# Will this change to a Trainium2 kernel pass its check?

The kernel runs 3 model parts in a row (bertl, mixerl, mpt1b) on the 8 cores of one Trainium2 chip. It is written with Tile and Bass and kept as a source tree under src/, which a build step joins into one file. The check builds it, runs it in the instruction-level simulator with the race detector on, and compares the outputs with a reference. The source before the change passes.

## The change

~~~diff
--- a/src/bertl/attention.py
+++ b/src/bertl/attention.py
@@ -5,6 +5,9 @@
     yield from inproj.queries_keys(k, b)
     yield from inproj.values(k, b)
 def _uses(k, s, names, pairs):
+    names = names + [n for n in sorted(k.used, key=str) if isinstance(n, str)]
+    pairs = sorted({*pairs, *(n for n in k.used if not isinstance(n, str))})
+    k.used.clear()
     for line in (s.pe, s.act, s.dve):
         if line.n:
             s.ends(line.last(), *(k.a[n] for n in names), *(k.a.pairs[i] for i in pairs))
@@ -17,19 +20,22 @@
 def head(k, b):
     names = [f"x{j}" for j in range(5 * b, 5 * b + 5)] + [f"xT{b}", "ident", "wq", "wk", "wv", "cols0", "q", "kk", "v", "bv"]
     with Section(k, f"head{b}") as s:
-        other = iter(())
-        if b:
+        if b == 0:
+            for j in range(5):
+                inproj.flip_tile(k, j)
+            columns_early(k)
+            run(_qkv(k, 0))
+        else:
             other = scores.both(k, 0, ((0, 4), (4, 1)))
+            for j in range(5, 10):
+                inproj.flip_tile(k, j, dve=False)
+                run(other, 1)
+            weave(inproj.queries_keys(k, 1), other, 2)
+            weave(inproj.values(k, 1), other, 1)
+            run(other)
             names += ["part", "row"]
-        for j in range(5 * b, 5 * b + 5):
-            inproj.flip_tile(k, j)
-            if j == 1:
-                columns_early(k)
-            run(other, 2)
-        weave(_qkv(k, b), other)
-        run(other)
         _uses(k, s, names + (["nm"] if b else ["vecs0"]), range(4))
-NAMES = ["q", "kk", "v", "row", "p0", "p1", "p2", "ones"]
+NAMES = ["q", "kk", "v", "row", "ones"]
 NORM = ["ls", "rec"]
 def block0(k):
     with Section(k, "block0") as s:
@@ -37,15 +43,15 @@
         weave(probs.mixed(k, 0, 0, 3, k.a["mixA"], 0), other)
         weave(probs.mixed(k, 0, 3, 2, k.a["mixA"], 3), other)
         run(other)
-        _uses(k, s, NAMES + NORM + ["nm", "part", "ident", "mixA"], range(4))
+        _uses(k, s, NAMES + NORM + ["nm", "part", "ident", "mixA"], [2, 3])
 def tile5(k):
     with Section(k, "tile5") as s:
         run(probs.mixed(k, 1, 0, 1, k.a["mixA"], 5))
-        _uses(k, s, NAMES + NORM + ["mixA"], range(3))
-def group_b(k, steps, last):
+        _uses(k, s, NAMES + NORM + ["mixA"], [2])
+def group_b(k, steps):
     if k.mix_b is None:
         k.mix_b = probs.mixed(k, 1, 1, 4, k.a["mixB"], 0)
     with Section(k, "group_b") as s:
-        run(k.mix_b, None if last else steps)
-        _uses(k, s, NAMES + (NORM + ["mixB"] if last else []), range(3))
+        run(k.mix_b, steps)
+        _uses(k, s, NAMES + ([] if steps else NORM + ["mixB"]), [2])
 
--- a/src/bertl/inproj.py
+++ b/src/bertl/inproj.py
@@ -1,6 +1,6 @@
 from src.bertl.config import COL
 from src.common.ctx import ACT, ALU
-def flip_tile(k, j):
+def flip_tile(k, j, dve=True):
     nc, a, s = k.nc, k.a, k.s
     x, out = a[f"x{j}"], a[f"xT{j // 5}"]
     c = slice(j % 5 * 128, (j % 5 + 1) * 128)
@@ -14,7 +14,7 @@
             mm = nc.tensor.matmul(bank[:, n * 128 : (n + 1) * 128], lhsT=x[:, f::8], rhs=a["ident"][:], start=True, stop=True)
         full = s.pe.mark(mm)
         src, dst = bank.rearrange("p (n t) -> p n t", n=4), out[:, 4 * half : 4 * half + 4, c]
-        if half:
+        if half and dve:
             s.dve.wait(full)
             k.free[i] = s.dve.mark(nc.vector.tensor_copy(out=dst, in_=src))
         else:
--- a/src/bertl/plan.py
+++ b/src/bertl/plan.py
@@ -2,16 +2,25 @@
 PLAN = {
     "part": (4384, (128, 10, 2, 2), F32, 0, 1),
     "bv": (4544, (128, 128), BF, 0, 0),
-    "wo": (34816, (128, 8, 1024), BF, 0, 2),
-    "wu": (51200, (128, 8, 512), BF, 0, 2),
-    "wd": (59392, (128, 4, 1024), BF, 0, 2),
-    "recvA": (86016, (128, 8, 96), BF, 0, 2),
-    "recvB": (87552, (128, 8, 64), BF, 0, 2),
-    "allxA0": (88576, (128, 8, 8, 48), BF, 0, 1),
-    "allxA1": (94720, (128, 8, 8, 48), BF, 0, 1),
-    "allxB": (100864, (128, 8, 8, 64), BF, 0, 2),
+    "wo": (34816, (128, 8, 1024), BF, 0, 1),
+    "hi": (34816, (96, 1024), BF, 2, 3),
+    "lo": (36864, (96, 1024), BF, 2, 3),
+    "hidB": (38912, (128, 4, 4, 128), BF, 3, 4),
+    "wu": (51200, (128, 8, 512), BF, 0, 3),
+    "wd": (59392, (128, 4, 1024), BF, 0, 4),
+    "recvA": (86016, (128, 8, 96), BF, 0, 1),
+    "recvB": (87552, (128, 8, 64), BF, 0, 1),
+    "y0B": (86016, (64, 1024), BF, 4, 4),
+    "allxA0": (88576, (128, 8, 8, 48), BF, 0, 2),
+    "allxA1": (94720, (128, 8, 8, 48), BF, 0, 2),
+    "allxB": (100864, (128, 8, 8, 64), BF, 1, 3),
     "xT0": (129536, (128, 8, 640), BF, 0, 0),
     "xT1": (139776, (128, 8, 640), BF, 0, 0),
+    "s": (133632, (128, 1024), F32, 1, 2),
+    "t": (137728, (128, 1024), F32, 1, 4),
+    "s2": (141824, (128, 1024), F32, 1, 4),
+    "x1TA": (145920, (128, 2, 8, 48), BF, 1, 1),
+    "t2": (145920, (128, 1024), F32, 2, 4),
     "wq": (150016, (128, 8, 128), BF, 0, 0),
     "wk": (152064, (128, 8, 128), BF, 0, 0),
     "wv": (154112, (128, 8, 128), BF, 0, 0),
@@ -23,39 +32,31 @@
     "p0": (168960, (128, 2, 512), BF, 0, 1),
     "p1": (171008, (128, 2, 512), BF, 0, 1),
     "p2": (173056, (128, 2, 512), BF, 0, 1),
+    "p3": (150016, (128, 2, 512), BF, 1, 1),
     "ls": (175104, (128, 512), F32, 0, 1),
     "rec": (177152, (128, 512), F32, 0, 1),
     "mixA": (179200, (128, 8, 96), BF, 0, 1),
     "mixB": (180736, (128, 8, 64), BF, 0, 1),
-    "s": (133632, (128, 1024), F32, 1, 3),
-    "t": (137728, (128, 1024), F32, 1, 3),
-    "s2": (141824, (128, 1024), F32, 1, 3),
-    "t2": (145920, (128, 1024), F32, 1, 3),
-    "hi": (150016, (96, 1024), BF, 1, 2),
-    "lo": (152064, (96, 1024), BF, 1, 2),
-    "x1TA": (154112, (128, 2, 8, 48), BF, 1, 1),
-    "hidB": (156160, (128, 4, 4, 128), BF, 2, 2),
-    "y0B": (176640, (64, 1024), BF, 2, 2),
     "xbA": (183808, (96, 1024), F32, 0, 1),
     "xbB": (187904, (64, 1024), F32, 0, 1),
     "xoA": (192000, (96, 1024), BF, 0, 0),
     "xoB": (194048, (64, 1024), BF, 0, 0),
+    "nrmB": (192000, (64, 1024), BF, 1, 2),
     "nrmA": (196096, (96, 1024), BF, 1, 1),
     "r_bab": (198144, (96, 1024), F32, 0, 2),
-    "x1TB": (202240, (128, 8, 64), BF, 1, 1),
-    "hidA0": (203264, (128, 4, 3, 128), BF, 1, 1),
-    "hidA1": (206336, (128, 4, 3, 128), BF, 1, 1),
-    "y0A": (209408, (96, 1024), BF, 1, 3),
+    "x1TB": (202240, (128, 8, 64), BF, 2, 2),
+    "hidA0": (203264, (128, 4, 3, 128), BF, 2, 2),
+    "hidA1": (206336, (128, 4, 3, 128), BF, 2, 2),
+    "y0A": (209408, (96, 1024), BF, 2, 4),
 }
-PLAN["nrmB"] = (192000, (64, 1024), BF, 1, 1)
 for _i, _n in enumerate(("bo", "ga", "ba", "gm", "bm", "bd")):
-    PLAN["r_" + _n] = (67584 + 2048 * _i, (96, 1024), BF, 0, 3 if _n in ("gm", "bm") else 2)
+    PLAN["r_" + _n] = (67584 + 2048 * _i, (96, 1024), BF, 0, 4 if _n in ("gm", "bm") else 2)
 for _j in range(10):
     PLAN[f"x{_j}"] = (109056 + 2048 * _j, (128, 1024), BF, 0, 0)
 for _j in range(6):
-    PLAN[f"part{_j}"] = (109056 + 2048 * _j, (128, 1024), BF, 1, 2)
-    PLAN[f"rp{_j}"] = (121344 + 2048 * _j, (128, 1024), BF, 1, 2)
+    PLAN[f"part{_j}"] = (109056 + 2048 * _j, (128, 1024), BF, 2, 3)
+    PLAN[f"rp{_j}"] = (121344 + 2048 * _j, (128, 1024), BF, 1, 3)
 for _j in range(4):
-    PLAN[f"part{6 + _j}"] = (160256 + 2048 * _j, (128, 1024), BF, 2, 2)
-    PLAN[f"rp{6 + _j}"] = (168448 + 2048 * _j, (128, 1024), BF, 2, 2)
+    PLAN[f"part{6 + _j}"] = (43008 + 2048 * _j, (128, 1024), BF, 3, 4)
+    PLAN[f"rp{6 + _j}"] = (100864 + 2048 * _j, (128, 1024), BF, 4, 4)
 
--- a/src/bertl/probs.py
+++ b/src/bertl/probs.py
@@ -1,11 +1,12 @@
 from src.common.ctx import ACT, ALU
+LAG = 2
 def mixed(k, b, t0, n, mix, m0):
     nc, a = k.nc, k.a
     w = n * 128
     cols = slice((5 * b + t0) * 128, (5 * b + t0 + n) * 128)
     av, su = a.bank(4)[:, :w], a.bank(5)[:, :w]
     steps = []
-    for r in range(6):
+    for r in range(5 + LAG):
         s = k.s
         if r < 5:
             i = k.pair_turn = (k.pair_turn + 1) % 2
@@ -18,19 +19,21 @@
             for h in range(2):
                 one = slice(64 * h, 64 * h + 1)
                 mm = nc.tensor.matmul(pair[:, h, :w], lhsT=a["ones"][one, :], rhs=a["row"][one, cols], start=False, stop=True)
-            slot = k.p_turn = (k.p_turn + 1) % 3
+            slot = k.p_turn = (k.p_turn + 1) % 4
+            k.used |= {f"p{slot}", i}
             s.act.wait(s.pe.mark(mm), k.p_free[slot])
             e = s.act.mark(nc.scalar.activation(out=a[f"p{slot}"][:, :, :w], in_=pair[:, :, :w], func=ACT.Exp, scale=0.125))
             k.free[2 * i] = k.free[2 * i + 1] = e
             steps.append((e, slot))
-        if r > 0:
-            e, slot = steps[r - 1]
+        if r >= LAG:
+            e, slot = steps[r - LAG]
             p = a[f"p{slot}"]
+            k.used.add(f"p{slot}")
             s.pe.wait(e, k.free[4], k.free[5], k.v_ready[b])
-            for out, lhsT in ((av, a["v"][:, 5 * b + r - 1, :]), (su, a["ones"][:])):
+            for out, lhsT in ((av, a["v"][:, 5 * b + r - LAG, :]), (su, a["ones"][:])):
                 for h in range(2):
                     hp = slice(64 * h, 64 * h + 64)
-                    mm = nc.tensor.matmul(out[hp], lhsT=lhsT[:, hp], rhs=p[:, h, :w], start=r == 1, stop=r == 5)
+                    mm = nc.tensor.matmul(out[hp], lhsT=lhsT[:, hp], rhs=p[:, h, :w], start=r == LAG, stop=r == 4 + LAG)
             k.p_free[slot] = s.pe.mark(mm)
         yield
     s = k.s
--- a/src/common/ctx.py
+++ b/src/common/ctx.py
@@ -11,7 +11,8 @@
         self.a = self.sems = self.stream = self.pid = self.s = None
         self.free = [None] * 8
         self.turns = self.pair_turn = self.p_turn = self.unit = 0
-        self.p_free = [None] * 3
+        self.p_free = [None] * 4
+        self.used = set()
         self.xt_ready, self.qk_ready, self.v_ready, self.row_ready = {}, {}, {}, {}
         self.mix_b = None
 
--- a/src/common/plan.py
+++ b/src/common/plan.py
@@ -1,15 +1,15 @@
 from src.common.ctx import BF, F32
 PLAN = {
-    "ident": (0, (128, 128), BF, 0, 4),
-    "ones": (256, (128, 128), BF, 0, 4),
-    "selA": (1024, (128, 6, 96), BF, 0, 4),
-    "selB": (2176, (128, 4, 64), BF, 0, 4),
-    "s16": (2688, (128, 16), BF, 0, 4),
+    "ident": (0, (128, 128), BF, 0, 5),
+    "ones": (256, (128, 128), BF, 0, 5),
+    "selA": (1024, (128, 6, 96), BF, 0, 5),
+    "selB": (2176, (128, 4, 64), BF, 0, 5),
+    "s16": (2688, (128, 16), BF, 0, 5),
     "vecs0": (2816, (22, 128), BF, 0, 0),
-    "vecs1": (3072, (46, 128), BF, 0, 1),
-    "cols0": (3328, (128, 22), F32, 0, 2),
-    "cols1": (3424, (128, 46), F32, 0, 4),
+    "vecs1": (3072, (46, 128), BF, 0, 2),
+    "cols0": (3328, (128, 22), F32, 0, 3),
+    "cols1": (3424, (128, 46), F32, 0, 5),
 }
 for _i in range(8):
-    PLAN[f"ln{_i}"] = (3616 + 96 * _i, (128, 24), F32, 0, 4)
+    PLAN[f"ln{_i}"] = (3616 + 96 * _i, (128, 24), F32, 0, 5)
 
--- a/src/common/stream.py
+++ b/src/common/stream.py
@@ -1,4 +1,4 @@
-HEAD, BODY = 12, 3
+HEAD, BODY = 12, 4
 class Stream:
     def __init__(self, k):
         self.k, self.n, self.ring = k, 0, None
@@ -16,11 +16,21 @@
             for out, src in parts:
                 (queue or k.nc.sync).dma_start(out=out, in_=src).then_inc(sem, 16)
     def weight(self, tensor, src, c0=0):
+        k, ring = self.k, self.rings[self.ring]
         kt, m = tensor.shape[1], tensor.shape[2]
         rows = src[:, c0 : c0 + m].rearrange("(k p) m -> p k m", p=128)
-        step = max(1, 1024 // m)
-        for i in range(0, kt, step):
-            self.load(tensor, [(tensor[:, i : i + step, :], rows[:, i : i + step, :])])
+        step, at, counts = max(1, 1024 // m), self.turns[self.ring], [0] * len(ring)
+        self.n += 1
+        done = {}
+        with k.tc.tile_critical(name=f"load{self.n}", done=done):
+            for n, i in enumerate(range(0, kt, step)):
+                r = (at + n) % len(ring)
+                if counts[r]:
+                    k.nc.sync.wait_ge(ring[r], counts[r])
+                k.nc.sync.dma_start(out=tensor[:, i : i + step, :], in_=rows[:, i : i + step, :]).then_inc(ring[r], 16)
+                counts[r] += 16
+            done.update({(ring[r], c): [tensor[:]] for r, c in enumerate(counts) if c})
+        self.turns[self.ring] = at + n + 1
     def row(self, tensor, src):
         self.load(tensor, [(tensor[:], src[:].unsqueeze(0).broadcast_to(list(tensor.shape)))])
 
--- a/src/mixerl/plan.py
+++ b/src/mixerl/plan.py
@@ -1,27 +1,27 @@
 from src.common.ctx import BF, F32
 PLAN = {
-    "wtu": (6144, (128, 6, 512), BF, 0, 3),
-    "wtd": (12288, (128, 4, 768), BF, 0, 3),
-    "cwu": (18432, (128, 8, 512), BF, 0, 3),
-    "cwd": (26624, (128, 4, 1024), BF, 0, 3),
-    "r_gt": (79872, (96, 1024), BF, 0, 3),
-    "r_bt": (81920, (96, 1024), BF, 0, 3),
-    "r_bcd": (83968, (96, 1024), BF, 0, 3),
-    "h": (183808, (96, 1024), BF, 2, 2),
-    "ht": (185856, (128, 6, 128), BF, 2, 2),
-    "h1": (187392, (128, 4, 128), BF, 2, 2),
-    "o2": (188416, (128, 6, 128), BF, 2, 2),
-    "ot": (189952, (96, 1024), BF, 2, 2),
-    "x1m": (192000, (96, 1024), F32, 2, 3),
-    "n1": (196096, (96, 1024), BF, 2, 3),
-    "n1T": (203264, (128, 2, 8, 48), BF, 2, 3),
-    "alln0": (88576, (128, 8, 8, 48), BF, 2, 3),
-    "alln1": (94720, (128, 8, 8, 48), BF, 2, 3),
-    "mhid0": (109056, (128, 4, 3, 128), BF, 3, 3),
-    "mhid1": (112128, (128, 4, 3, 128), BF, 3, 3),
-    "y1": (204800, (96, 1024), BF, 3, 4),
+    "wtu": (6144, (128, 6, 512), BF, 0, 4),
+    "wtd": (12288, (128, 4, 768), BF, 0, 4),
+    "cwu": (18432, (128, 8, 512), BF, 0, 4),
+    "cwd": (26624, (128, 4, 1024), BF, 0, 4),
+    "r_gt": (79872, (96, 1024), BF, 0, 4),
+    "r_bt": (81920, (96, 1024), BF, 0, 4),
+    "r_bcd": (83968, (96, 1024), BF, 0, 4),
+    "h": (183808, (96, 1024), BF, 3, 3),
+    "ht": (185856, (128, 6, 128), BF, 2, 3),
+    "h1": (187392, (128, 4, 128), BF, 3, 3),
+    "o2": (188416, (128, 6, 128), BF, 3, 3),
+    "ot": (189952, (96, 1024), BF, 2, 3),
+    "x1m": (192000, (96, 1024), F32, 3, 4),
+    "n1": (196096, (96, 1024), BF, 3, 4),
+    "n1T": (203264, (128, 2, 8, 48), BF, 3, 4),
+    "alln0": (88576, (128, 8, 8, 48), BF, 3, 4),
+    "alln1": (94720, (128, 8, 8, 48), BF, 3, 4),
+    "mhid0": (109056, (128, 4, 3, 128), BF, 4, 4),
+    "mhid1": (112128, (128, 4, 3, 128), BF, 4, 4),
+    "y1": (204800, (96, 1024), BF, 4, 5),
 }
-for _j, _at in enumerate((67584, 69632, 71680, 77824, 131584, 86016)):
-    PLAN[f"mpart{_j}"] = (115200 + 2048 * _j, (128, 1024), BF, 3, 3)
-    PLAN[f"mrp{_j}"] = (_at, (128, 1024), BF, 3, 3)
+for _j, _at in enumerate((67584, 69632, 71680, 77824, 133632, 135680)):
+    PLAN[f"mpart{_j}"] = (115200 + 2048 * _j, (128, 1024), BF, 4, 4)
+    PLAN[f"mrp{_j}"] = (_at, (128, 1024), BF, 3, 4)
 
--- a/src/mpt1b/plan.py
+++ b/src/mpt1b/plan.py
@@ -1,17 +1,17 @@
 from src.common.ctx import BF, F32
 PLAN = {
-    "palln": (127488, (128, 8, 8, 32), BF, 3, 4),
-    "phT": (88576, (128, 16, 256), BF, 4, 4),
-    "phid": (96768, (128, 8, 2, 128), BF, 4, 4),
-    "pn": (117248, (96, 1024), BF, 4, 4),
-    "pnT": (119296, (128, 8, 32), BF, 4, 4),
+    "palln": (127488, (128, 8, 8, 32), BF, 4, 5),
+    "phT": (88576, (128, 16, 256), BF, 5, 5),
+    "phid": (96768, (128, 8, 2, 128), BF, 5, 5),
+    "pn": (117248, (96, 1024), BF, 5, 5),
+    "pnT": (119296, (128, 8, 32), BF, 5, 5),
 }
 for _i in range(4):
-    PLAN[f"pwd{_i}"] = (34816 + 8192 * _i, (128, 8, 512), BF, 3, 4)
+    PLAN[f"pwd{_i}"] = (34816 + 8192 * _i, (128, 8, 512), BF, 5, 5)
 for _i in range(2):
-    PLAN[f"pwu{_i}"] = (150016 + 16384 * _i, (128, 16, 512), BF, 3, 4)
+    PLAN[f"pwu{_i}"] = (150016 + 16384 * _i, (128, 16, 512), BF, 2, 5)
 for _i in range(8):
-    PLAN[f"prp{_i}"] = (100864 + 1024 * _i, (128, 512), BF, 3, 4)
-    PLAN[f"ppart{_i}"] = (109056 + 1024 * _i, (128, 512), BF, 4, 4)
-    PLAN[f"y2_{_i}"] = (67584 + 1024 * _i, (16, 512), BF, 4, 4)
+    PLAN[f"prp{_i}"] = (100864 + 1024 * _i, (128, 512), BF, 5, 5)
+    PLAN[f"ppart{_i}"] = (109056 + 1024 * _i, (128, 512), BF, 5, 5)
+    PLAN[f"y2_{_i}"] = (67584 + 1024 * _i, (16, 512), BF, 5, 5)
 
--- a/src/schedule.py
+++ b/src/schedule.py
@@ -19,7 +19,8 @@
     k = Ctx(tc, ins, outs)
     k.a = Arena(tc.nc, plan_of([plan.PLAN, bertl_plan.PLAN, mixerl_plan.PLAN, mpt1b_plan.PLAN]))
     k.sems, k.stream = Sems(tc), stream.Stream(k)
-    k.every = [tc.nc.dram_tensor(f"every{i}", list(o.shape), BF) for i, o in enumerate(outs)]
+    k.every = [tc.nc.dram_tensor(f"every{i}", list(o.shape), BF) for i, o in enumerate(outs[:2])]
+    k.pieces = [tc.nc.dram_tensor(f"piece{i}", [128, 512], BF) for i in range(len(PIECES))]
     with tc.manual_schedule():
         tc.nc.scalar.preload_act_table_set("natural_log_exp_and_others")
         consts.matrices(k)
@@ -42,6 +43,9 @@
 def rows_out(k, link, i, first, last, src):
     dst = k.every[i][128 * first : 128 * last, :].rearrange("(j r q) c -> j r q c", r=8, q=16)
     link.gather(dst, src, "R (j q) c -> S j R q c", q=16)
+def copy_out(k, i, tiles):
+    for j in tiles:
+        k.nc.sync.dma_start(out=k.outs[i][128 * j : 128 * j + 128, :], in_=k.every[i][128 * j : 128 * j + 128, :])
 def first_link(k):
     a = k.a
     with Link(k, "attention", 4, [a[n][:] for n in ("recvA", "recvB", "allxA0", "allxA1")]) as link:
@@ -52,9 +56,9 @@
         attention.block0(k)
         attention.tile5(k)
         link.scatter(a["recvA"][:], a["mixA"][:], "R p S t -> S p R t")
-        attention.group_b(k, 3, False)
+        attention.group_b(k, 4)
         rows.out_proj(k, "A")
-        attention.group_b(k, None, True)
+        attention.group_b(k, None)
         k.nc.scalar.preload_act_table_set("gelu_apprx_tanh_and_others")
         link.scatter(a["recvB"][:], a["mixB"][:], "R p S t -> S p R t")
         rows.flip(k, "A")
@@ -91,6 +95,7 @@
             up(k, "wu", "allxB", "hidB", m, "bertl")
         for j in (6, 7):
             mlp.down(k, a["wd"], a["hidB"], j - 6, a[f"part{j}"])
+        mpt1b_loads.up(k)
         tokens.up(k)
         tokens.down(k)
         link.scatter(a["ot"][:], a["o2"][:], "R (S q) j c -> S (j q) (R c)", S=8, q=16)
@@ -105,13 +110,15 @@
             link.gather(a[f"alln{c}"][:], a["n1T"][:, c], "R p k t -> S p R k t")
         channels.keep(k)
         mlp.down(k, a["wd"], a["hidB"], 3, a["part9"])
-        mpt1b_loads.down(k)
         for j in range(6, 10):
             send_part(k, link, f"rp{j}", f"part{j}")
+        mpt1b_loads.down(k)
         rows_out(k, link, 0, 0, 6, a["y0A"][:])
         for c in range(2):
             for m in range(4):
                 up(k, "cwu", f"alln{c}", f"mhid{c}", m, "mixerl")
+            if c == 0:
+                copy_out(k, 0, range(6))
             for j in range(3 * c, 3 * c + 3):
                 mlp.down(k, a["cwd"], a[f"mhid{c}"], j % 3, a[f"mpart{j}"])
                 send_part(k, link, f"mrp{j}", f"mpart{j}")
@@ -119,14 +126,14 @@
                     rows.add_up(k, "B", [6, 7, 8, 9])
                     rows.second_norm(k, "B")
                     rows_out(k, link, 0, 6, 10, a["y0B"][:])
-                    mpt1b_loads.up(k)
+                if j == 3:
+                    copy_out(k, 0, range(6, 10))
         channels.finish(k, 0)
         mpt1b_rows.norm(k)
         channels.finish(k, 1)
-        k.nc.sync.dma_start(out=k.outs[0][:, :], in_=k.every[0][:, :])
 def fourth_link(k):
     a = k.a
-    every = [k.every[1][:, :], *(k.every[2][128 * g : 128 * g + 128, 512 * n : 512 * n + 512] for g, n in PIECES)]
+    every = [k.every[1][:, :], *(p[:, :] for p in k.pieces)]
     with Link(k, "mpt", 18, [a[n][:] for n in ("palln", *(f"prp{i}" for i in range(8)))] + every) as link:
         mpt1b_rows.flip(k)
         link.gather(a["palln"][:], a["pnT"][:], "R p k t -> S p R k t")
@@ -134,7 +141,7 @@
         rows_out(k, link, 1, 0, 6, a["y1"][:])
         for m in range(8):
             mlp.up(k, a[f"pwu{m // 4}"], a["phT"], a["phid"], m, None, 0, wm=m % 4)
-        k.nc.sync.dma_start(out=k.outs[1][:, :], in_=k.every[1][:, :])
+        copy_out(k, 1, range(6))
         for i, (g, n) in enumerate(PIECES):
             mlp.down(k, a[f"pwd{n}"], a["phid"], g, a[f"ppart{i}"])
             link.scatter(a[f"prp{i}"][:], a[f"ppart{i}"][:], "R (S x) n -> S (R x) n", S=8)
@@ -144,8 +151,7 @@
             finish_piece(k, link, i)
 def finish_piece(k, link, i):
     g, n = PIECES[i]
-    at = k.every[2][128 * g : 128 * g + 128, 512 * n : 512 * n + 512]
     mpt1b_rows.finish(k, i)
-    link.gather(at.rearrange("(j r q) c -> j r q c", r=8, q=8), k.a[f"y2_{i}"][:], "R (j q) c -> S j R q c", q=8)
-    k.nc.sync.dma_start(out=k.outs[2][128 * g : 128 * g + 128, 512 * n : 512 * n + 512], in_=at)
+    link.gather(k.pieces[i][:, :].rearrange("(j r q) c -> j r q c", r=8, q=8), k.a[f"y2_{i}"][:], "R (j q) c -> S j R q c", q=8)
+    k.nc.sync.dma_start(out=k.outs[2][128 * g : 128 * g + 128, 512 * n : 512 * n + 512], in_=k.pieces[i][:, :])
 
~~~

## Review

The change rewrites lifetimes in several plan files, the probability slots, the weight loads and the output copies. In which order do the links, loads and sections run in src/schedule.py?

~~~text
$ cat -n src/schedule.py | sed -n '1,80p'
1	from src.bertl import attention, rows
2	from src.bertl import config as bertl
3	from src.bertl import loads as bertl_loads
4	from src.bertl import plan as bertl_plan
5	from src.common import consts, mlp, plan, stream
6	from src.common.arena import Arena, plan_of
7	from src.common.ctx import BF, Ctx
8	from src.common.exchange import Link
9	from src.common.section import Sems
10	from src.mixerl import channels, tokens
11	from src.mixerl import config as mixerl
12	from src.mixerl import loads as mixerl_loads
13	from src.mixerl import plan as mixerl_plan
14	from src.mpt1b import loads as mpt1b_loads
15	from src.mpt1b import plan as mpt1b_plan
16	from src.mpt1b import rows as mpt1b_rows
17	from src.mpt1b.config import LAG, PIECES
18	def run(tc, ins, outs):
19	    k = Ctx(tc, ins, outs)
20	    k.a = Arena(tc.nc, plan_of([plan.PLAN, bertl_plan.PLAN, mixerl_plan.PLAN, mpt1b_plan.PLAN]))
21	    k.sems, k.stream = Sems(tc), stream.Stream(k)
22	    k.every = [tc.nc.dram_tensor(f"every{i}", list(o.shape), BF) for i, o in enumerate(outs)]
23	    with tc.manual_schedule():
24	        tc.nc.scalar.preload_act_table_set("natural_log_exp_and_others")
25	        consts.matrices(k)
26	        bertl_loads.head(k)
27	        k.pid = tc.nc.sync.partition_id()
28	        bertl_loads.own_rows(k)
29	        k.stream.use(stream.BODY)
30	        bertl_loads.rest(k)
31	        bertl_loads.vectors(k, "vecs1", mixerl.VECS)
32	        mixerl_loads.weights(k)
33	        first_link(k)
34	        second_link(k)
35	        third_link(k)
36	        fourth_link(k)
37	def up(k, w, x, hid, m, layer):
38	    cols, col = ("cols0", bertl.COL["b_up"]) if layer == "bertl" else ("cols1", mixerl.COL["b_c0up"])
39	    mlp.up(k, k.a[w], k.a[x], k.a[hid], m, k.a[cols], col)
40	def send_part(k, link, dst, src):
41	    link.scatter(k.a[dst][:], k.a[src][:], "R (S q) n -> S (R q) n", S=8)
42	def rows_out(k, link, i, first, last, src):
43	    dst = k.every[i][128 * first : 128 * last, :].rearrange("(j r q) c -> j r q c", r=8, q=16)
44	    link.gather(dst, src, "R (j q) c -> S j R q c", q=16)
45	def first_link(k):
46	    a = k.a
47	    with Link(k, "attention", 4, [a[n][:] for n in ("recvA", "recvB", "allxA0", "allxA1")]) as link:
48	        attention.head(k, 0)
49	        attention.head(k, 1)
50	        rows.residual(k)
51	        rows.biases(k)
52	        attention.block0(k)
53	        attention.tile5(k)
54	        link.scatter(a["recvA"][:], a["mixA"][:], "R p S t -> S p R t")
55	        attention.group_b(k, 3, False)
56	        rows.out_proj(k, "A")
57	        attention.group_b(k, None, True)
58	        k.nc.scalar.preload_act_table_set("gelu_apprx_tanh_and_others")
59	        link.scatter(a["recvB"][:], a["mixB"][:], "R p S t -> S p R t")
60	        rows.flip(k, "A")
61	        for c in range(2):
62	            link.gather(a[f"allxA{c}"][:], a["x1TA"][:, c], "R p k t -> S p R k t")
63	def second_link(k):
64	    a = k.a
65	    with Link(k, "tokens", 9, [a["allxB"][:], *(a[f"rp{j}"][:] for j in range(6)), a["ht"][:], a["ot"][:]]) as link:
66	        rows.out_proj(k, "B")
67	        for m in range(4):
68	            up(k, "wu", "allxA0", "hidA0", m, "bertl")
69	        rows.flip(k, "B")
70	        link.gather(a["allxB"][:], a["x1TB"][:], "R p k t -> S p R k t")
71	        consts.columns(k, "vecs1", "cols1", 5)
72	        rows.keep(k, "A")
73	        for j in range(3):
74	            mlp.down(k, a["wd"], a["hidA0"], j, a[f"part{j}"])
75	            send_part(k, link, f"rp{j}", f"part{j}")
76	        for m in range(4):
77	            up(k, "wu", "allxA1", "hidA1", m, "bertl")
78	        rows.add_up(k, "A", [0, 1, 2], residual=True)
79	        for j in range(3, 6):
80	            mlp.down(k, a["wd"], a["hidA1"], j - 3, a[f"part{j}"])
~~~

What follows in src/schedule.py from line 81 to the end, where the mixer and the mpt links lie?

~~~text
$ cat -n src/schedule.py | sed -n '81,150p'
81	            send_part(k, link, f"rp{j}", f"part{j}")
82	        rows.keep(k, "B")
83	        up(k, "wu", "allxB", "hidB", 0, "bertl")
84	        rows.add_up(k, "A", [3, 4])
85	        up(k, "wu", "allxB", "hidB", 1, "bertl")
86	        rows.add_up(k, "A", [5])
87	        rows.second_norm(k, "A")
88	        tokens.norm(k)
89	        link.scatter(a["ht"][:], a["h"][:], "R (j q) (S c) -> S (R q) j c", S=8, q=16)
90	        for m in range(2, 4):
91	            up(k, "wu", "allxB", "hidB", m, "bertl")
92	        for j in (6, 7):
93	            mlp.down(k, a["wd"], a["hidB"], j - 6, a[f"part{j}"])
94	        tokens.up(k)
95	        tokens.down(k)
96	        link.scatter(a["ot"][:], a["o2"][:], "R (S q) j c -> S (j q) (R c)", S=8, q=16)
97	        mlp.down(k, a["wd"], a["hidB"], 2, a["part8"])
98	        channels.norm(k)
99	def third_link(k):
100	    a = k.a
101	    outs = [a[n][:] for n in ("alln0", "alln1", *(f"mrp{j}" for j in range(6)), *(f"rp{j}" for j in range(6, 10)))]
102	    with Link(k, "channels", 14, [*outs, k.every[0][0:768, :], k.every[0][768:1280, :]]) as link:
103	        channels.flip(k)
104	        for c in range(2):
105	            link.gather(a[f"alln{c}"][:], a["n1T"][:, c], "R p k t -> S p R k t")
106	        channels.keep(k)
107	        mlp.down(k, a["wd"], a["hidB"], 3, a["part9"])
108	        mpt1b_loads.down(k)
109	        for j in range(6, 10):
110	            send_part(k, link, f"rp{j}", f"part{j}")
111	        rows_out(k, link, 0, 0, 6, a["y0A"][:])
112	        for c in range(2):
113	            for m in range(4):
114	                up(k, "cwu", f"alln{c}", f"mhid{c}", m, "mixerl")
115	            for j in range(3 * c, 3 * c + 3):
116	                mlp.down(k, a["cwd"], a[f"mhid{c}"], j % 3, a[f"mpart{j}"])
117	                send_part(k, link, f"mrp{j}", f"mpart{j}")
118	                if j == 0:
119	                    rows.add_up(k, "B", [6, 7, 8, 9])
120	                    rows.second_norm(k, "B")
121	                    rows_out(k, link, 0, 6, 10, a["y0B"][:])
122	                    mpt1b_loads.up(k)
123	        channels.finish(k, 0)
124	        mpt1b_rows.norm(k)
125	        channels.finish(k, 1)
126	        k.nc.sync.dma_start(out=k.outs[0][:, :], in_=k.every[0][:, :])
127	def fourth_link(k):
128	    a = k.a
129	    every = [k.every[1][:, :], *(k.every[2][128 * g : 128 * g + 128, 512 * n : 512 * n + 512] for g, n in PIECES)]
130	    with Link(k, "mpt", 18, [a[n][:] for n in ("palln", *(f"prp{i}" for i in range(8)))] + every) as link:
131	        mpt1b_rows.flip(k)
132	        link.gather(a["palln"][:], a["pnT"][:], "R p k t -> S p R k t")
133	        mpt1b_rows.gains(k)
134	        rows_out(k, link, 1, 0, 6, a["y1"][:])
135	        for m in range(8):
136	            mlp.up(k, a[f"pwu{m // 4}"], a["phT"], a["phid"], m, None, 0, wm=m % 4)
137	        k.nc.sync.dma_start(out=k.outs[1][:, :], in_=k.every[1][:, :])
138	        for i, (g, n) in enumerate(PIECES):
139	            mlp.down(k, a[f"pwd{n}"], a["phid"], g, a[f"ppart{i}"])
140	            link.scatter(a[f"prp{i}"][:], a[f"ppart{i}"][:], "R (S x) n -> S (R x) n", S=8)
141	            if i >= LAG:
142	                finish_piece(k, link, i - LAG)
143	        for i in range(len(PIECES) - LAG, len(PIECES)):
144	            finish_piece(k, link, i)
145	def finish_piece(k, link, i):
146	    g, n = PIECES[i]
147	    at = k.every[2][128 * g : 128 * g + 128, 512 * n : 512 * n + 512]
148	    mpt1b_rows.finish(k, i)
149	    link.gather(at.rearrange("(j r q) c -> j r q c", r=8, q=8), k.a[f"y2_{i}"][:], "R (j q) c -> S j R q c", q=8)
150	    k.nc.sync.dma_start(out=k.outs[2][128 * g : 128 * g + 128, 512 * n : 512 * n + 512], in_=at)
~~~

Lines 18-150 of src/schedule.py showed four links in a row and the loads ahead of the first, with the arena built from four plan tables. How does src/common/arena.py turn an offset and two lifetime numbers into memory and into a reuse order?

~~~text
$ cat -n src/common/arena.py | sed -n '1,37p'
1	from src.common.ctx import BF, F32
2	BASE = 16512
3	SIZE = 212800
4	BYTES = {BF: 2, F32: 4}
5	def plan_of(layers):
6	    plan = {}
7	    for rows in layers:
8	        for name, row in rows.items():
9	            assert name not in plan, name
10	            plan[name] = row
11	    return plan
12	def check(plan):
13	    spans = []
14	    for name, (off, shape, dt, first, last) in plan.items():
15	        size = BYTES[dt]
16	        for n in shape[1:]:
17	            size *= n
18	        assert off % 32 == 0 and off + size <= SIZE, (name, off, size)
19	        spans.append((off, off + size, first, last, name))
20	    spans.sort()
21	    for i, (lo, hi, first, last, name) in enumerate(spans):
22	        for lo2, hi2, first2, last2, name2 in spans[i + 1 :]:
23	            if lo2 >= hi:
24	                break
25	            assert last < first2 or last2 < first, f"{name} [{lo}, {hi}) and {name2} [{lo2}, {hi2}) share bytes in one phase"
26	class Arena:
27	    def __init__(self, nc, plan):
28	        check(plan)
29	        self.nc, self.plan, self.placed = nc, plan, {}
30	        self.pairs = [nc.alloc_psum_tensor(f"pair{i}", [128, 2, 512], F32) for i in range(4)]
31	    def __getitem__(self, name):
32	        if name not in self.placed:
33	            off, shape, dt, _, _ = self.plan[name]
34	            self.placed[name] = self.nc.alloc_sbuf_tensor_at(name, list(shape), dt, offset=BASE + off)
35	        return self.placed[name]
36	    def bank(self, i):
37	        return self.pairs[i // 2][:, i % 2, :]
~~~

The rest of src/schedule.py showed the output copies, the gathers into the DRAM tensors and the weight loads of the last layer in the third link. How does src/common/section.py build semaphores, waits and the list of tiles that a section ends?

~~~text
$ cat -n src/common/section.py | sed -n '1,45p'
1	class Line:
2	    def __init__(self, section, eng, sem):
3	        self.section, self.eng, self.sem, self.n, self.seen = section, eng, sem, 0, {}
4	    def mark(self, inst):
5	        inst.then_inc(self.sem, 1)
6	        self.n += 1
7	        return self, self.n
8	    def wait(self, *marks):
9	        for m in marks:
10	            if m is not None and m[0].section is self.section and self.seen.get(m[0], 0) < m[1]:
11	                self.eng.wait_ge(m[0].sem, m[1])
12	                self.seen[m[0]] = m[1]
13	    def last(self):
14	        return (self, self.n) if self.n else None
15	class Sems:
16	    def __init__(self, tc):
17	        names = ("pe", "act", "dve", "pool")
18	        self.sets = [{n: tc.alloc_semaphore(f"{n}_{i}") for n in names} for i in range(3)]
19	        self.turn = 0
20	    def take(self):
21	        self.turn += 1
22	        return self.sets[self.turn % len(self.sets)]
23	class Section:
24	    def __init__(self, k, name):
25	        self.k, self.name = k, name
26	    def __enter__(self):
27	        nc, sems = self.k.nc, self.k.sems.take()
28	        self.pe = Line(self, nc.tensor, sems["pe"])
29	        self.act = Line(self, nc.scalar, sems["act"])
30	        self.dve = Line(self, nc.vector, sems["dve"])
31	        self.pool = Line(self, nc.gpsimd, sems["pool"])
32	        self.done = {}
33	        self.k.s = self
34	        self.guard = self.k.tc.tile_critical(name=self.name, done=self.done)
35	        self.guard.__enter__()
36	        return self
37	    def ends(self, mark, *tensors):
38	        if mark[0].section is self:
39	            self.done.setdefault((mark[0].sem, mark[1]), []).extend(t[:] for t in tensors)
40	    def __exit__(self, *exc):
41	        if exc[0] is None:
42	            for line in (self.pe, self.act, self.dve, self.pool):
43	                if line.n:
44	                    self.done.setdefault((line.sem, line.n), [])
45	        return self.guard.__exit__(*exc)
~~~

The third link in src/schedule.py showed the weight loads that the change moves between statements. How do the rings and turns in src/common/stream.py hand out semaphores and counts before the change?

~~~text
$ cat -n src/common/stream.py | sed -n '1,25p'
1	HEAD, BODY = 12, 3
2	class Stream:
3	    def __init__(self, k):
4	        self.k, self.n, self.ring = k, 0, None
5	        self.rings = {n: [k.tc.alloc_semaphore(f"load{n}_{i}") for i in range(n)] for n in (HEAD, BODY)}
6	        self.turns = {HEAD: 0, BODY: 0}
7	        self.use(HEAD)
8	    def use(self, ring):
9	        self.ring = ring
10	    def load(self, tensor, parts, queue=None):
11	        k, ring = self.k, self.rings[self.ring]
12	        sem = ring[self.turns[self.ring] % len(ring)]
13	        self.turns[self.ring] += 1
14	        self.n += 1
15	        with k.tc.tile_critical(name=f"load{self.n}", done={(sem, 16 * len(parts)): [tensor[:]]}):
16	            for out, src in parts:
17	                (queue or k.nc.sync).dma_start(out=out, in_=src).then_inc(sem, 16)
18	    def weight(self, tensor, src, c0=0):
19	        kt, m = tensor.shape[1], tensor.shape[2]
20	        rows = src[:, c0 : c0 + m].rearrange("(k p) m -> p k m", p=128)
21	        step = max(1, 1024 // m)
22	        for i in range(0, kt, step):
23	            self.load(tensor, [(tensor[:, i : i + step, :], rows[:, i : i + step, :])])
24	    def row(self, tensor, src):
25	        self.load(tensor, [(tensor[:], src[:].unsqueeze(0).broadcast_to(list(tensor.shape)))])
~~~

The four links in src/schedule.py carry a number each (4, 9, 14, 18) and a list of destinations. What does src/common/exchange.py do with them, and what orders a local copy out of DRAM after a gather?

~~~text
$ cat -n src/common/exchange.py | sed -n '1,21p'
1	from src.common import layout
2	class Link:
3	    def __init__(self, k, name, sends, outs):
4	        self.k, self.name, self.n = k, name, 0
5	        self.guard = k.tc.collective(replica_groups=layout.GROUPS, shared_outs=outs, sems=sends)
6	    def __enter__(self):
7	        self.cc = self.guard.__enter__()
8	        self.k.link = self
9	        return self
10	    def __exit__(self, *exc):
11	        assert exc[0] or self.n == len(self.cc.sems), (self.name, self.n)
12	        return self.guard.__exit__(*exc)
13	    def _send(self, out, in_, **word):
14	        sem = self.cc.sems[self.n]
15	        self.n += 1
16	        inc = self.cc.remote_dma_broadcast_einops(out, in_, remote_sem=sem, **word)
17	        self.cc.wait_inc(sem, inc, acquire=[out])
18	    def scatter(self, out, in_, pattern, **sizes):
19	        self._send(out, in_, rearrange=pattern, sizes=sizes or None)
20	    def gather(self, out, in_, pattern, **sizes):
21	        self._send(out, in_, repeat=pattern, sizes=sizes or None)
~~~

The change rewrites the step loop of src/bertl/probs.py and the uses lists. What do lines 1-47 of src/bertl/probs.py set and wait for before the change?

~~~text
$ cat -n src/bertl/probs.py | sed -n '1,47p'
1	from src.common.ctx import ACT, ALU
2	def mixed(k, b, t0, n, mix, m0):
3	    nc, a = k.nc, k.a
4	    w = n * 128
5	    cols = slice((5 * b + t0) * 128, (5 * b + t0 + n) * 128)
6	    av, su = a.bank(4)[:, :w], a.bank(5)[:, :w]
7	    steps = []
8	    for r in range(6):
9	        s = k.s
10	        if r < 5:
11	            i = k.pair_turn = (k.pair_turn + 1) % 2
12	            pair = a.pairs[i]
13	            keys = slice((5 * b + r) * 128, (5 * b + r + 1) * 128)
14	            s.pe.wait(k.free[2 * i], k.row_ready[b])
15	            for h in range(2):
16	                hp = slice(64 * h, 64 * h + 64)
17	                nc.tensor.matmul(pair[:, h, :w], lhsT=a["kk"][hp, keys], rhs=a["q"][hp, cols], start=True, stop=False)
18	            for h in range(2):
19	                one = slice(64 * h, 64 * h + 1)
20	                mm = nc.tensor.matmul(pair[:, h, :w], lhsT=a["ones"][one, :], rhs=a["row"][one, cols], start=False, stop=True)
21	            slot = k.p_turn = (k.p_turn + 1) % 3
22	            s.act.wait(s.pe.mark(mm), k.p_free[slot])
23	            e = s.act.mark(nc.scalar.activation(out=a[f"p{slot}"][:, :, :w], in_=pair[:, :, :w], func=ACT.Exp, scale=0.125))
24	            k.free[2 * i] = k.free[2 * i + 1] = e
25	            steps.append((e, slot))
26	        if r > 0:
27	            e, slot = steps[r - 1]
28	            p = a[f"p{slot}"]
29	            s.pe.wait(e, k.free[4], k.free[5], k.v_ready[b])
30	            for out, lhsT in ((av, a["v"][:, 5 * b + r - 1, :]), (su, a["ones"][:])):
31	                for h in range(2):
32	                    hp = slice(64 * h, 64 * h + 64)
33	                    mm = nc.tensor.matmul(out[hp], lhsT=lhsT[:, hp], rhs=p[:, h, :w], start=r == 1, stop=r == 5)
34	            k.p_free[slot] = s.pe.mark(mm)
35	        yield
36	    s = k.s
37	    s.act.wait(k.p_free[slot])
38	    k.free[5] = s.act.mark(nc.scalar.activation(out=a["ls"][:, :w], in_=su, func=ACT.Ln))
39	    s.act.wait(k.free[5], k.free[4])
40	    e = s.act.mark(nc.scalar.activation(out=a["rec"][:, :w], in_=a["ls"][:, :w], func=ACT.Exp, scale=-1.0))
41	    s.dve.wait(e, k.p_free[slot])
42	    view = "p (j s q) -> p j s q"
43	    out = mix[:].rearrange("p s (j q) -> p j s q", q=16)[:, m0 : m0 + n]
44	    k.free[4] = s.dve.mark(nc.vector.tensor_tensor(
45	        out=out, in0=av.rearrange(view, s=8, q=16), in1=a["rec"][:, :w].rearrange(view, s=8, q=16), op=ALU.mult,
46	    ))
47	    yield
~~~

The first link in src/schedule.py calls head, block0, tile5 and group_b, which the change rewrites. What do lines 1-50 of src/bertl/attention.py run, in which order, and with which tiles in the uses lists?

~~~text
$ cat -n src/bertl/attention.py | sed -n '1,50p'
1	from src.bertl import inproj, probs, scores
2	from src.common.order import run, weave
3	from src.common.section import Section
4	def _qkv(k, b):
5	    yield from inproj.queries_keys(k, b)
6	    yield from inproj.values(k, b)
7	def _uses(k, s, names, pairs):
8	    for line in (s.pe, s.act, s.dve):
9	        if line.n:
10	            s.ends(line.last(), *(k.a[n] for n in names), *(k.a.pairs[i] for i in pairs))
11	def columns_early(k):
12	    nc, a, s = k.nc, k.a, k.s
13	    out = a.bank(7)[:, :22]
14	    s.dve.wait(s.pe.mark(nc.tensor.matmul(out, lhsT=a["vecs0"][:], rhs=a["ident"][:22, :22], start=True, stop=True)))
15	    k.free[7] = s.dve.mark(nc.vector.tensor_copy(out=a["cols0"][:], in_=out))
16	    s.act.wait(k.free[7])
17	def head(k, b):
18	    names = [f"x{j}" for j in range(5 * b, 5 * b + 5)] + [f"xT{b}", "ident", "wq", "wk", "wv", "cols0", "q", "kk", "v", "bv"]
19	    with Section(k, f"head{b}") as s:
20	        other = iter(())
21	        if b:
22	            other = scores.both(k, 0, ((0, 4), (4, 1)))
23	            names += ["part", "row"]
24	        for j in range(5 * b, 5 * b + 5):
25	            inproj.flip_tile(k, j)
26	            if j == 1:
27	                columns_early(k)
28	            run(other, 2)
29	        weave(_qkv(k, b), other)
30	        run(other)
31	        _uses(k, s, names + (["nm"] if b else ["vecs0"]), range(4))
32	NAMES = ["q", "kk", "v", "row", "p0", "p1", "p2", "ones"]
33	NORM = ["ls", "rec"]
34	def block0(k):
35	    with Section(k, "block0") as s:
36	        other = scores.both(k, 1, ((0, 1), (1, 4)))
37	        weave(probs.mixed(k, 0, 0, 3, k.a["mixA"], 0), other)
38	        weave(probs.mixed(k, 0, 3, 2, k.a["mixA"], 3), other)
39	        run(other)
40	        _uses(k, s, NAMES + NORM + ["nm", "part", "ident", "mixA"], range(4))
41	def tile5(k):
42	    with Section(k, "tile5") as s:
43	        run(probs.mixed(k, 1, 0, 1, k.a["mixA"], 5))
44	        _uses(k, s, NAMES + NORM + ["mixA"], range(3))
45	def group_b(k, steps, last):
46	    if k.mix_b is None:
47	        k.mix_b = probs.mixed(k, 1, 1, 4, k.a["mixB"], 0)
48	    with Section(k, "group_b") as s:
49	        run(k.mix_b, None if last else steps)
50	        _uses(k, s, NAMES + (NORM + ["mixB"] if last else []), range(3))
~~~

Arena lines 12-25 assert alignment, size and that tiles sharing bytes do not share a phase, and lines 30-35 allocate the pairs and place the tiles; Line.wait at section lines 8-12 skips marks of older sections, so it adds no wait across sections. Open hazards: p3 over wq, part6-9 and hidB under pwd0/pwd1, rp6-9 over allxB, mrp4/mrp5 over s, pwu over first-link tiles, plus one-critical weight loads. Which tiles does src/bertl/rows.py touch?

~~~text
$ cat -n src/bertl/rows.py | sed -n '1,80p'
1	from src.bertl.config import COL, EPS, GROUPS
2	from src.common import norms
3	from src.common.ctx import ALU
4	from src.common.flip import flip_rows
5	from src.common.section import Section
6	S = {"A": ("s", "t", 0, 3), "B": ("s2", "t2", 1, 2)}
7	def residual(k):
8	    a = k.a
9	    with Section(k, "residual") as s:
10	        for n in "AB":
11	            rows = GROUPS[n][1]
12	            m = s.pool.mark(k.nc.gpsimd.tensor_tensor(out=a["xb" + n][:], in0=a["xo" + n][:], in1=a["r_bo"][:rows], op=ALU.add))
13	        s.ends(m, a["xbA"], a["xbB"], a["xoA"], a["xoB"], a["r_bo"])
14	def biases(k):
15	    a = k.a
16	    with Section(k, "biases") as s:
17	        m = s.pool.mark(k.nc.gpsimd.tensor_tensor(out=a["r_bab"][:], in0=a["r_ba"][:], in1=a["r_bd"][:], op=ALU.add))
18	        s.ends(m, a["r_bab"], a["r_ba"], a["r_bd"])
19	def out_proj(k, g):
20	    nc, a = k.nc, k.a
21	    rows = GROUPS[g][1]
22	    sn, _, i, pair = S[g]
23	    with Section(k, "out_proj" + g) as s:
24	        marks = []
25	        for n in range(2):
26	            c, bank = slice(n * 512, (n + 1) * 512), a.pairs[pair][:rows, n, :]
27	            for r in range(8):
28	                mm = nc.tensor.matmul(bank, lhsT=a["recv" + g][:, r, :], rhs=a["wo"][:, r, c], start=r == 0, stop=r == 7)
29	            full = s.pe.mark(mm)
30	            s.dve.wait(full)
31	            m = s.dve.mark(nc.vector.tensor_tensor(out=a[sn][:rows, c], in0=bank, in1=a["xb" + g][:, c], op=ALU.add))
32	            marks.append(norms.half_stats(k, a[f"ln{i}"], n, a[sn][:rows, c], m))
33	        mean, r, m = norms.rstd(k, a[f"ln{i}"], rows, EPS, *marks)
34	        for n in range(2):
35	            c = slice(n * 512, (n + 1) * 512)
36	            m = norms.center(k, s.dve, a["nrm" + g][:, c], a[sn][:rows, c], mean, r, m)
37	        s.ends(full, a["recv" + g], a["wo"])
38	        s.ends(m, a.pairs[pair], a["xb" + g], a[sn], a[f"ln{i}"], a["nrm" + g])
39	def flip(k, g):
40	    a = k.a
41	    rows, pair = GROUPS[g][1], S[g][3]
42	    x1T = a["x1T" + g]
43	    out = (lambda f: x1T[:, :, f, :]) if g == "A" else (lambda f: x1T[:, f, :])
44	    with Section(k, "flip" + g) as s:
45	        marks = flip_rows(k, a["nrm" + g][:], rows, pair, out, a["cols0"], COL["g_a"], COL["b_a"])
46	        for m in marks:
47	            s.ends(m, x1T, a.pairs[pair], a["cols0"])
48	        s.ends(s.pe.last(), a["nrm" + g], a["ident"])
49	def keep(k, g):
50	    a = k.a
51	    rows = GROUPS[g][1]
52	    sn, tn, i, _ = S[g]
53	    mean, r = a[f"ln{i}"][:rows, 12:13], a[f"ln{i}"][:rows, 16:17]
54	    x, t = a[sn][:rows], a[tn][:rows]
55	    with Section(k, "keep" + g) as s:
56	        m = norms.affine(k, s.dve, x, t, x, mean, r, a["r_ga"][:rows], a["r_bab"][:rows])
57	        if g == "A":
58	            s.act.wait(m)
59	            hi = s.act.mark(k.nc.scalar.copy(out=a["hi"][:], in_=x))
60	            s.dve.wait(hi)
61	            m = s.dve.mark(k.nc.vector.tensor_tensor(out=a["lo"][:], in0=x, in1=a["hi"][:], op=ALU.subtract))
62	            s.ends(m, a["hi"], a["lo"])
63	        s.ends(m, a[sn], a[tn], a[f"ln{i}"], a["r_ga"], a["r_bab"])
64	def add_up(k, g, js, residual=False):
65	    nc, a = k.nc, k.a
66	    tiles, rows = GROUPS[g]
67	    pair = S[g][3]
68	    first = [] if g == "B" else [(a["ident"][:rows, :rows], "hi"), (a["ident"][:rows, :rows], "lo")]
69	    parts = (first if residual else []) + [(a["sel" + g][:, j - tiles[0], :], f"rp{j}") for j in js]
70	    with Section(k, "add_up" + g) as s:
71	        for n in range(2):
72	            c, bank = slice(n * 512, (n + 1) * 512), a.pairs[pair][:rows, n, :]
73	            for lhsT, src in parts:
74	                start = src == ("hi" if g == "A" else f"rp{tiles[0]}")
75	                mm = nc.tensor.matmul(bank, lhsT=lhsT, rhs=a[src][:, c], start=start, stop=src == f"rp{tiles[-1]}")
76	        m = s.pe.mark(mm)
77	        s.ends(m, a.pairs[pair], *(a[src] for _, src in parts))
78	        if js:
79	            s.ends(m, a["sel" + g])
80	        if residual:
~~~

The uses lists in src/bertl/attention.py name tiles at the end of each section, so the meaning of done and of unlisted tiles decides the p-slot and pair hazards. Section and Stream both hand a done dictionary to tile_critical. What do the documentation pages say about this argument and about tiles not listed?

~~~text
$ grep -rnE 'tile_critical|shared_outs|done=|wait_inc|manual_schedule' docs
(library or docs, not printed)
~~~

The lines of rows.py showed that it writes s, t, s2, t2, hi, lo and reads rp tiles, and the grep pointed to docs/trainium-docs/programming-models/02-tile.md lines 118-200 for done. What do lines 118-196 of the page say about values, shared semaphores and left-out tensors?

~~~text
$ cat -n docs/trainium-docs/programming-models/02-tile.md | sed -n '118,196p'
(library or docs, not printed)
~~~

The page lines 147-160 say of sections with done= that listed values count from the entry, that sections can share a semaphore, that alloc_sbuf_tensor_at placements on shared bytes under different names are aliases, ordered outside section bodies and at their edges, and that a section keeps its drains when its done= omits a tensor written in the context or a tensor placed by alloc_sbuf_tensor_at. The plan of bertl was seen in pieces of the change; the rows between wv and p0 were not shown. Which offsets and phases do q, kk, v, row and nm have in src/bertl/plan.py, so that pwu0 and pwu1 can be checked?

~~~text
$ cat -n src/bertl/plan.py | sed -n '12,32p'
12	    "allxB": (100864, (128, 8, 8, 64), BF, 0, 2),
13	    "xT0": (129536, (128, 8, 640), BF, 0, 0),
14	    "xT1": (139776, (128, 8, 640), BF, 0, 0),
15	    "wq": (150016, (128, 8, 128), BF, 0, 0),
16	    "wk": (152064, (128, 8, 128), BF, 0, 0),
17	    "wv": (154112, (128, 8, 128), BF, 0, 0),
18	    "q": (156160, (128, 1280), BF, 0, 1),
19	    "kk": (158720, (128, 1280), BF, 0, 1),
20	    "v": (161280, (128, 10, 128), BF, 0, 1),
21	    "nm": (163840, (128, 10, 128), BF, 0, 1),
22	    "row": (166400, (128, 1280), BF, 0, 1),
23	    "p0": (168960, (128, 2, 512), BF, 0, 1),
24	    "p1": (171008, (128, 2, 512), BF, 0, 1),
25	    "p2": (173056, (128, 2, 512), BF, 0, 1),
26	    "ls": (175104, (128, 512), F32, 0, 1),
27	    "rec": (177152, (128, 512), F32, 0, 1),
28	    "mixA": (179200, (128, 8, 96), BF, 0, 1),
29	    "mixB": (180736, (128, 8, 64), BF, 0, 1),
30	    "s": (133632, (128, 1024), F32, 1, 3),
31	    "t": (137728, (128, 1024), F32, 1, 3),
32	    "s2": (141824, (128, 1024), F32, 1, 3),
~~~

Those lines put q to mixB between 156160 and 181760 with last phase 1. Does the changed kernel pass the check?

## Verdict

1. The plan places tiles anew. Arena line 25 refuses shared bytes only within one phase; comparing the rows finds none: pwu0 and pwu1 cover 150016-182784 from phase 2, where q to mixB end in phase 1.
2. Real order comes from Tile: uses of alloc_sbuf_tensor_at placements on shared bytes under different names are ordered outside section bodies and at their edges (02-tile.md line 154). p3 follows head1's reads of wq; hi, lo, hidB and part6-9 follow out_projB's read of wo; pwd now follows the sends of part6-9 and the last down on wd and hidB.
3. Peers' writes: rp6-9 lie on allxB, whose readers stand in the second link, ahead of the third link's entry. mrp4 and mrp5 lie on s, used by group A in the second link. prp follows add_upB's read of rp6-9. The entry likely waits for these aliases; its code was not read.
4. Four p slots with lag 2: a slot written in step r is read in r+2 and comes round four writes later (step 0's in step 4, the others in a later call); within a section p_free waits. Across sections k.used lists slots and pairs; out_projA uses pair 3, the open accumulation pair 2.
5. One section per weight: the wait for counts[r] precedes each repeated increment; Tile counts from entry.
6. Row copies follow rows_out and its acquire; pieces are separate tensors.
7. Heaviest is the sync queue blocking at pwu, pwd or copies: they wait for earlier traced work, and no later sync load feeds it. It likely comes out clean.

Forecast: passes.

## The check

~~~text
tile_stack_bertl_mixerl_mpt1b.py: 31 modules, 1109 lines
Relative error of output 0 in the simulator: 3.111e-03
Relative error of output 1 in the simulator: 4.534e-03
Relative error of output 2 in the simulator: 5.281e-03
1 passed
~~~

## What the pass rests on

The changed kernel passed with errors of 3.111e-03, 4.534e-03 and 5.281e-03, which answers the question but names no cause. The plan puts part6-9 and pwd1 on the same bytes, 43008-51200, so the place of mpt1b_loads.down behind the sends is the order to remove. How does the check come out with the load back ahead of the sends?

The third link calls mpt1b_loads.down after the sends of part6 to part9. The plan puts pwd1 at 43008 to 51200 (8 x 512 x 2 = 8192 bytes), and part6 to part9 on the same bytes (four times 2048). Tile orders the uses of such aliases (placed by alloc_sbuf_tensor_at under different names) outside section bodies and at their edges, so here the place of the load behind the sends keeps the parts alive until they are sent. With the load traced first, the sends should wait for it and then read weight bytes in place of the parts, which is an ordered but stale read.

~~~diff
--- a/src/schedule.py
+++ b/src/schedule.py
@@ -110,9 +110,9 @@
             link.gather(a[f"alln{c}"][:], a["n1T"][:, c], "R p k t -> S p R k t")
         channels.keep(k)
         mlp.down(k, a["wd"], a["hidB"], 3, a["part9"])
+        mpt1b_loads.down(k)
         for j in range(6, 10):
             send_part(k, link, f"rp{j}", f"part{j}")
-        mpt1b_loads.down(k)
         rows_out(k, link, 0, 0, 6, a["y0A"][:])
         for c in range(2):
             for m in range(4):
~~~

Bad read: the build should go through, and the simulator likely reports that the send of part6 reads bytes last written through pwd1, with the text "potentially conflicting with", in the third link.

~~~text
tile_stack_bertl_mixerl_mpt1b.py: 31 modules, 1109 lines
E   concourse.bass_interp.WorkerFailure: Worker process crashed during simulation: 1 (exit code 1), 3 (exit code 1), 4 (exit code 1), 7 (exit code 1), 8 (exit code 1)
E   Worker 1 raised RuntimeError: Attempt to read data for sbuf tensor timed_kernel/part6_1722 (id: 104) accessed memory that's potentially conflicting with
E     - timed_kernel/pwd1_1995 (debug: Some(OpDebugInfo(OpDebugInfoData { op_name: None, tensorizer_id: None, filename: Some("tile_stack_bertl_mixerl_mpt1b.py"), lineno: Some(55), bass_funcname: Some("common_arena__Arena.__getitem__"), kernel_name: Some("test_tile_stack_bertl_mixerl_mpt1b:timed_kernel"), 
E    [len(self.mem_ids) = 172]
E   caused by RuntimeError: in instruction I-2028: OpDebugInfo(OpDebugInfoData { op_name: None, tensorizer_id: None, filename: Some("tile_stack_bertl_mixerl_mpt1b.py"), lineno: Some(87), bass_funcname: Some("common_exchange__Link._send"), kernel_name: Some("test_tile_stack_bertl_mixerl_mpt1b:timed_kernel"), 
E   (The other workers' errors are in this exception's `raised`, and on stderr.)
1 failed
~~~

## Why

In src/schedule.py the changed third link issues the sends of part6 to part9 before mpt1b_loads.down. The changed src/bertl/plan.py puts these tiles at 43008 to 51200, the bytes of pwd1 in src/mpt1b/plan.py. With the load moved back ahead of the sends, worker 1 stopped in Link._send: its read of part6 met bytes last written through pwd1. That run bears out this order alone; the runs do not isolate the p slots, the weight sections in src/common/stream.py, the other moved tiles or the row copies. In these sources, the load ahead of the sends held while part6 to part9 lay at 160256 to 168448, apart from pwd1; on shared bytes, the sends ahead of the load held and the reverse failed.

Read before the verdict: src/schedule.py:1-80, src/schedule.py:81-150, src/common/arena.py:1-37, src/common/section.py:1-45, src/common/stream.py:1-25, src/common/exchange.py:1-21, src/bertl/probs.py:1-47, src/bertl/attention.py:1-50, src/bertl/rows.py:1-80, docs/trainium-docs/programming-models/02-tile.md:118-196, src/bertl/plan.py:12-32.
